# Will this change to a Trainium2 kernel pass its check?

The kernel runs 3 model parts in a row (wan, longf, mobilellm) on the 8 cores of one Trainium2 chip. It is written with Tile and Bass and kept as a source tree under src/, which a build step joins into one file. The check builds it, runs it in the instruction-level simulator with the race detector on, and compares the outputs with a reference. The source before the change passes.

## The change

~~~diff
--- a/src/wan/layer.py
+++ b/src/wan/layer.py
@@ -22,10 +22,11 @@
     k.tc.no_sync_barrier()
     norm1.modulate(k, hT, shift, scale)
     cos, sin = begin.angles(k, wide)
-    memT, ssq = memory.turn(k, k.stream["w_mem"].at(0, 0, D)), k.tile("w_ssq", [1, 640], F32)
+    ssq = k.tile("w_ssq", [1, 640], F32)
     enter("w_kv")
     k.tc.no_sync_barrier()
     kr = kvq.keys(k, hT, cos, sin, ssq)
+    memT = memory.turn(k, k.stream["w_mem"].at(0, 0, D))
     mem_keys = memory.keys(k, memT, ssq)
     sums = kvq.sum_keys(k, ssq)
     k.tc.no_sync_barrier()
~~~

## Review

The change moves memory.turn and its stream lookup from before kvq.keys to after it, and past the enter("w_kv") line. The question here is what src/wan/layer.py does around these lines: which tiles, streams and barriers stand before and after the moved call.

~~~text
$ cat -n src/wan/layer.py | sed -n '1,80p'
1	from src.common.kernel import ALU, F32
2	from src.wan import attn_out, begin, cross, ffn, kvq, memory, modulation, norm1
3	from src.wan.attention import SelfAttention
4	from src.wan.config import D
5	def project(k, enter):
6	    act = modulation.silu(k)
7	    k.tc.no_sync_barrier()
8	    enter("w_start")
9	    raw = begin.load_angles(k)
10	    enter("w_mem")
11	    early = modulation.Slice(k, act, "w_w_mod01", 384)
12	    early.part(0, 0, 12)
13	    sent = early.send()
14	    rows = begin.early_vectors(k)
15	    x = [k.stream[f"w_x{d}"].at(0, 0, D) for d in range(4)]
16	    z = norm1.normalize(k, x)
17	    wide = begin.expand(k, raw)
18	    hT = norm1.turn(k, z)
19	    k.tc.no_sync_barrier()
20	    enter("w_norm")
21	    shift, scale = modulation.first(k, sent)
22	    k.tc.no_sync_barrier()
23	    norm1.modulate(k, hT, shift, scale)
24	    cos, sin = begin.angles(k, wide)
25	    memT, ssq = memory.turn(k, k.stream["w_mem"].at(0, 0, D)), k.tile("w_ssq", [1, 640], F32)
26	    enter("w_kv")
27	    k.tc.no_sync_barrier()
28	    kr = kvq.keys(k, hT, cos, sin, ssq)
29	    mem_keys = memory.keys(k, memT, ssq)
30	    sums = kvq.sum_keys(k, ssq)
31	    k.tc.no_sync_barrier()
32	    got = {}
33	    def finish_keys():
34	        k.tc.no_sync_barrier()
35	        got["rk"] = kvq.norms(k, sums)
36	        got["keys"] = kvq.swap_keys(k, kr, got["rk"])
37	        k.tc.no_sync_barrier()
38	    q, query_sums = kvq.queries(k, hT, cos, sin, finish_keys)
39	    k.tc.no_sync_barrier()
40	    values, xT = kvq.values(k, hT, rows), norm1.own(k, x)
41	    rq = kvq.query_scales(k, query_sums)
42	    v_theirs, arrived = kvq.swap_values(k, values)
43	    attention = SelfAttention(k, q, rq, got["keys"], (values, v_theirs))
44	    mem_values = memory.Values(k, memT, rows)
45	    share = lambda: memory.share(k, mem_keys, mem_values.pay, got["rk"][:, 512:640])
46	    return attention, arrived, xT, modulation.Slice(k, act, "w_w_mod25", 768), mem_values, share
47	def run(k, enter, later):
48	    attention, arrived, xT, late, mem_values, share = project(k, enter)
49	    enter("w_q", arrived)
50	    begin.late_vectors(k)
51	    enter("w_attn", arrived)
52	    got = {}
53	    def spare(i):
54	        if i < 8:
55	            late.part(i // 4 * 384, i % 4 * 3, 3)
56	        else:
57	            mem_values.part(i % 4 * 3, 3)
58	        if i == 7:
59	            got["rows"] = late.send()
60	    attention.run({i: lambda i=i: spare(i) for i in range(12)})
61	    arrived = attention.arrived
62	    passes = attn_out.Passes(k, k.stream["w_w_o"])
63	    mem = share()
64	    passes.add(attention.all[0], 0)
65	    k.tc.no_sync_barrier()
66	    k.columns.turn(k, "w_vec1")
67	    gate, shift2, scale2, gate2 = modulation.rest(k, got["rows"])
68	    for name, g in (("b_o", gate), ("b_down", gate2)):
69	        k.nc.vector.tensor_tensor(k.columns[name], k.columns[name], g, ALU.mult)
70	    x = attn_out.with_bias(k, "w_x_o", xT, "b_o")
71	    k.tc.no_sync_barrier()
72	    passes.add(attention.all[1], 1)
73	    passes.add(attention.all[2], 2, last=True)
74	    enter("w_out", arrived)
75	    k.tc.no_sync_barrier()
76	    x1, low = attn_out.self_out(k, passes, x, gate)
77	    later.load(k)
78	    k.tc.no_sync_barrier()
79	    enter("w_cq", arrived)
80	    x1 = attn_out.with_bias(k, "w_x_co", x1, "b_co")
~~~

Layer.py shows memory.turn(w_mem) and the w_ssq tile ahead of enter("w_kv") at line 26 and kvq.keys at line 28; the changed order puts the turn after the keys. The enter calls name phases such as w_mem, w_norm and w_kv. Where in src/ are the names w_mem, memT, w_ssq and w_kv placed or loaded?

~~~text
$ grep -rnE 'w_mem\b|w_memT|w_mem_|w_ssq|w_kv|"w_norm"|w_memt' src
src/wan/config.py:5:STAGES = ["w_start", "w_mem", "w_norm", "w_kv", "w_q", "w_attn", "w_out", "w_cq", "w_cross", "w_co", "w_norm2", "w_up", "w_down", "w_end"]
src/wan/layer.py:10:    enter("w_mem")
src/wan/layer.py:20:    enter("w_norm")
src/wan/layer.py:25:    memT, ssq = memory.turn(k, k.stream["w_mem"].at(0, 0, D)), k.tile("w_ssq", [1, 640], F32)
src/wan/layer.py:26:    enter("w_kv")
src/wan/kvq.py:38:    rows = k.tile("w_ssq_all", [4, 640], F32)
src/wan/kvq.py:72:    ssq, rows = k.tile("w_ssq_q", [1, 512], F32), k.tile("w_ssq_q_all", [4, 512], F32)
src/wan/plan.py:9:        Need("w_vec0_rows", 256, "w_start", "w_mem"),
src/wan/plan.py:13:        Need("w_z", 8 * D, "w_start", "w_norm"),
src/wan/plan.py:14:        Need("row_stats", 4 * 128, "w_start", "w_norm"),
src/wan/plan.py:15:        *(Need(f"row{i}_{what}", 32, "w_start", "w_norm") for i in (0, 2) for what in ("mean_var", "rstd")),
src/wan/plan.py:16:        *(Need(f"row_low{d}", 32, "w_start", "w_norm") for d in range(2)),
src/wan/plan.py:17:        Need("w_cosn", 512, "w_start", "w_norm"),
src/wan/plan.py:18:        Need("w_sinn", 512, "w_start", "w_norm"),
src/wan/plan.py:19:        Need("w_wide_angles", 2048, "w_start", "w_norm"),
src/wan/plan.py:25:        Need("w_mod01", 96, "w_start", "w_norm"),
src/wan/plan.py:27:        Need("w_memT", 2 * D, "w_mem", "w_attn"),
src/wan/plan.py:28:        Need("w_mem_k", 4 * 384, "w_mem", "w_out"),
src/wan/plan.py:29:        Need("w_mem_sq", 2 * 384, "w_mem", "w_kv"),
src/wan/plan.py:30:        Need("w_ssq", 4 * 640, "w_mem", "w_q"),
src/wan/plan.py:31:        Need("w_hT", 2 * K * 512, "w_norm", "w_q"),
src/wan/plan.py:32:        Need("w_xT", 2 * D, "w_kv", "w_out"),
src/wan/plan.py:33:        Need("w_kg", 2048, "w_kv", "w_q"),
src/wan/plan.py:34:        Need("w_sq", 2048, "w_kv", "w_q"),
src/wan/plan.py:35:        Need("w_t1", 2048, "w_kv", "w_q"),
src/wan/plan.py:36:        Need("w_t2", 2048, "w_kv", "w_q"),
src/wan/plan.py:37:        Need("w_kr", 3072, "w_kv", "w_kv"),
src/wan/plan.py:38:        Need("w_ssq_all", 4 * 640, "w_kv", "w_kv"),
src/wan/plan.py:39:        Need("w_ssq_q", 2048, "w_kv", "w_attn"),
src/wan/plan.py:40:        Need("w_ssq_q_all", 2048, "w_kv", "w_q"),
src/wan/plan.py:41:        Need("w_rq", 32, "w_kv", "w_out"),
src/wan/plan.py:42:        Need("w_rk", 4 * 640, "w_kv", "w_out"),
src/wan/plan.py:43:        Need("w_k_mine", 3072, "w_kv", "w_attn"),
src/wan/plan.py:44:        Need("w_k_theirs", 3072, "w_kv", "w_attn"),
src/wan/plan.py:45:        Need("w_v_mine", 3072, "w_kv", "w_attn"),
src/wan/plan.py:46:        Need("w_v_theirs", 3072, "w_kv", "w_attn"),
src/wan/plan.py:49:        Need("w_q", 3072, "w_kv", "w_attn"),
src/wan/plan.py:51:        Need("w_mem_pay", 1536, "w_attn", "w_cross"),
src/wan/plan.py:52:        Need("w_mem_kv", 8 * 1536, "w_attn", "w_cross"),
src/wan/plan.py:83:    group = lambda name, last: Weight("w_w_" + name, D, [(0, 384, "w_mem")], last, source(name))
(51 lines in all)
~~~

plan.py lists w_memT from w_mem to w_attn. In plan.py, how long do the tiles around w_memT live?

~~~text
$ cat -n src/wan/plan.py | sed -n '1,80p'
1	from concourse import bass
2	from src.common.arena import Need
3	from src.common.attend import unit_needs
4	from src.common.norm import norm_needs
5	from src.common.stream import Weight, even, plain
6	from src.wan.config import D, K, UNITS
7	def needs():
8	    n = [
9	        Need("w_vec0_rows", 256, "w_start", "w_mem"),
10	        Need("w_vec0", 4 * 93, "w_start", "w_cq"),
11	        Need("w_cond_rows", 256, "w_start", "w_start"),
12	        Need("w_rows", 2 * 384, "w_start", "w_attn"),
13	        Need("w_z", 8 * D, "w_start", "w_norm"),
14	        Need("row_stats", 4 * 128, "w_start", "w_norm"),
15	        *(Need(f"row{i}_{what}", 32, "w_start", "w_norm") for i in (0, 2) for what in ("mean_var", "rstd")),
16	        *(Need(f"row_low{d}", 32, "w_start", "w_norm") for d in range(2)),
17	        Need("w_cosn", 512, "w_start", "w_norm"),
18	        Need("w_sinn", 512, "w_start", "w_norm"),
19	        Need("w_wide_angles", 2048, "w_start", "w_norm"),
20	        Need("w_cos", 1024, "w_start", "w_q"),
21	        Need("w_sin", 1024, "w_start", "w_q"),
22	        Need("w_silu", 24, "w_start", "w_attn"),
23	        Need("w_mod_row", 4 * 768, "w_start", "w_attn"),
24	        Need("w_mod_all", 4 * 768, "w_start", "w_attn"),
25	        Need("w_mod01", 96, "w_start", "w_norm"),
26	        Need("w_gain", 4 * 12, "w_start", "w_q"),
27	        Need("w_memT", 2 * D, "w_mem", "w_attn"),
28	        Need("w_mem_k", 4 * 384, "w_mem", "w_out"),
29	        Need("w_mem_sq", 2 * 384, "w_mem", "w_kv"),
30	        Need("w_ssq", 4 * 640, "w_mem", "w_q"),
31	        Need("w_hT", 2 * K * 512, "w_norm", "w_q"),
32	        Need("w_xT", 2 * D, "w_kv", "w_out"),
33	        Need("w_kg", 2048, "w_kv", "w_q"),
34	        Need("w_sq", 2048, "w_kv", "w_q"),
35	        Need("w_t1", 2048, "w_kv", "w_q"),
36	        Need("w_t2", 2048, "w_kv", "w_q"),
37	        Need("w_kr", 3072, "w_kv", "w_kv"),
38	        Need("w_ssq_all", 4 * 640, "w_kv", "w_kv"),
39	        Need("w_ssq_q", 2048, "w_kv", "w_attn"),
40	        Need("w_ssq_q_all", 2048, "w_kv", "w_q"),
41	        Need("w_rq", 32, "w_kv", "w_out"),
42	        Need("w_rk", 4 * 640, "w_kv", "w_out"),
43	        Need("w_k_mine", 3072, "w_kv", "w_attn"),
44	        Need("w_k_theirs", 3072, "w_kv", "w_attn"),
45	        Need("w_v_mine", 3072, "w_kv", "w_attn"),
46	        Need("w_v_theirs", 3072, "w_kv", "w_attn"),
47	        Need("w_vec1_rows", 256, "w_q", "w_out"),
48	        Need("w_vec1", 4 * 72, "w_q", "l_qkv"),
49	        Need("w_q", 3072, "w_kv", "w_attn"),
50	        Need("w_mod25", 192, "w_attn", "l_attn"),
51	        Need("w_mem_pay", 1536, "w_attn", "w_cross"),
52	        Need("w_mem_kv", 8 * 1536, "w_attn", "w_cross"),
53	        Need("w_pT", 2 * 8192, "w_attn", "w_attn"),
54	        Need("w_mix", 3072, "w_attn", "w_out"),
55	        *(Need(f"w_mix_all{i}", 1024, "w_attn", "w_out") for i in range(3)),
56	        Need("w_x_o", 4 * D, "w_attn", "w_out"),
57	        Need("w_x1", 4 * D, "w_out", "w_cq"),
58	        Need("w_x1b", 2 * D, "w_out", "w_cq"),
59	        Need("w_x_co", 4 * D, "w_cq", "w_co"),
60	        Need("w_q2", 2 * D, "w_cq", "w_cross"),
61	        Need("w_q2_sq", 2 * D, "w_cq", "w_cross"),
62	        Need("w_rq2", 32, "w_cq", "w_cross"),
63	        Need("w_p2T", 2 * 2048, "w_cross", "w_cross"),
64	        Need("w_mix2", 2 * D, "w_cross", "w_co"),
65	        Need("w_x2", 4 * D, "w_co", "w_up"),
66	        Need("w_x2b", 2 * D, "w_co", "w_norm2"),
67	        *(Need(f"w_h2_{i}", 1024, "w_norm2", "w_up") for i in range(3)),
68	        Need("w_h2_both", 4 * D, "w_norm2", "w_up"),
69	        Need("w_x_down", 4 * D, "w_up", "l_attn"),
70	        Need("w_hid", 2 * UNITS * 256, "w_up", "l_qkv"),
71	        *(Need(f"w_part{i}", 1536, "w_down", "l_attn") for i in range(2)),
72	        *(Need(f"w_part_in{i}", 1536, "w_down", "l_attn") for i in range(2)),
73	        Need("w_ff", 4 * D, "w_down", "l_attn"),
74	        Need("w_y", D, "w_down", "l_attn"),
75	        Need("w_yT", 2 * D, "w_down", "m_out"),
76	        Need("w_yn", 2 * D, "l_attn", "m_end"),
77	    ]
78	    n += unit_needs("w_s", 2048, "w_attn", "w_attn", Need) + unit_needs("w_s2", 2048, "w_cross", "w_cross", Need)
79	    n += norm_needs("w_n2", K, 128, "w_norm2", "w_norm2", Need)
80	    return n + [x for w in weights(None) for x in w.needs()]
~~~

What do the remaining lines of plan.py declare for the w_mem stream and the groups at line 83, and up to which stage does each stay?

~~~text
$ cat -n src/wan/plan.py | sed -n '80,150p'
80	    return n + [x for w in weights(None) for x in w.needs()]
81	def weights(k):
82	    source = _sources(k) if k else lambda name, *how: None
83	    group = lambda name, last: Weight("w_w_" + name, D, [(0, 384, "w_mem")], last, source(name))
84	    return [Weight("w_w_mod01", D, [(0, 384, "w_start")], "w_norm", source("mod", 384, 0)),
85	            *(Weight(f"w_x{d}", 128, [(0, D, "w_start")], "w_kv", source("x", d)) for d in range(4)),
86	            group("k", "w_kv"), Weight("w_mem", 128, [(0, D, "w_mem")], "w_norm", source("mem"))] + [
87	            group(n, "w_attn" if n == "cv" else "w_kv") for n in ("ck", "q", "v", "cv")] + [
88	            Weight("w_w_mod25", D, [(0, 768, "w_norm")], "w_attn", source("mod", 768, 3072)),
89	            Weight("w_w_o", D, even(D, ["w_norm"] * 4), "w_out", source("o", "rows"), 3),
90	            Weight("w_w_cq", D, even(D, ["w_kv", "w_kv", "w_attn", "w_attn"]), "w_cq", source("cq", "columns")),
91	            Weight("w_w_co", D, even(D, ["w_attn", "w_attn", "w_out", "w_out"]), "w_co", source("co", "rows"), 3),
92	            Weight("w_w_up", D, [(0, 640, "w_out"), (640, 640, "w_out"), (1280, 960, "w_cq")], "w_up", source("up")),
93	            Weight("w_w_down", 2240, even(D, ["w_cq", "w_cq", "w_up", "w_up"]), "l_qkv", source("down"))]
94	def _sources(k):
95	    ins, sync, rank = k.ins, k.nc.sync, k.rank
96	    r = rank.on(sync)
97	    peer = [rank.peer(sync, e) for e in range(4)]
98	    def source(name, how=None, base=0):
99	        if name in ("x", "mem"):
100	            ap = ins["wan_" + name]
101	            return (lambda j, n, lo, width: ap[bass.ds(peer[how] * 128, 128), :]) if name == "x" else plain(ap)
102	        ap = ins["wan_w_" + name]
103	        if name == "mod":
104	            return lambda j, n, lo, width: ap[j * 128:(j + n) * 128, bass.ds(r * how + base, how)]
105	        if how == "rows":
106	            return lambda j, n, lo, width: ap[bass.ds(peer[j // 3] * 384 + j % 3 * 128, n * 128), lo:lo + width]
107	        if how == "columns":
108	            return lambda j, n, lo, width: ap[j * 128:(j + n) * 128, bass.ds(peer[lo // 384] * 384, width)]
109	        return plain(ap)
110	    return source
~~~

plan.py line 86 gives the w_mem weight w_norm as last stage, and the changed turn reads it after enter("w_kv"), a possible read of released bytes; line 27 keeps w_memT to w_attn. In src/common/stream.py, what happens to a weight's bytes and loads once its last stage ends?

~~~text
$ cat -n src/common/stream.py | sed -n '1,80p'
1	from src.common.arena import Need
2	from src.common.kernel import BF16, P, behind
3	RING, PIECE = 16, 3072
4	class Weight:
5	    def __init__(self, name, rows, cuts, last, source, run=99):
6	        self.name, self.rows, self.cuts, self.last, self.source, self.run = name, rows, cuts, last, source, run
7	        self.n, self.tiles = -(-rows // P), {}
8	    def needs(self):
9	        return [Need(f"{self.name}.{lo}", 2 * self.n * width, stage, self.last) for lo, width, stage in self.cuts]
10	    def over(self, lo=0, hi=1 << 30):
11	        return [self.tiles[first] for first, width, _ in self.cuts if first < hi and lo < first + width]
12	    def at(self, j, lo, width):
13	        first, _, _ = next(c for c in self.cuts if c[0] <= lo and lo + width <= c[0] + c[1])
14	        return self.tiles[first][0:min(P, self.rows - P * j), j, lo - first:lo - first + width]
15	def even(columns, stages):
16	    width = columns // len(stages)
17	    assert width * len(stages) == columns
18	    return [(i * width, width, s) for i, s in enumerate(stages)]
19	class Stream:
20	    def __init__(self, k, weights):
21	        self.k, self.weights, self.count = k, {w.name: w for w in weights}, 0
22	        self.after = None
23	        self.ring = [k.tc.alloc_semaphore(f"stream{i}") for i in range(RING)]
24	    def at(self, stage, after=None):
25	        self.after = after
26	        for w in self.weights.values():
27	            for lo, width, when in w.cuts:
28	                if when == stage:
29	                    self._load(w, lo, width)
30	    def _load(self, w, lo, width):
31	        tile = w.tiles[lo] = self.k.tile(f"{w.name}.{lo}", [P, w.n, width], BF16)
32	        step, full = min(w.run, max(1, round(PIECE / (2 * width)))), w.rows // P
33	        pieces = [(tile[:, j:min(j + step, full), :], w.source(j, min(step, full - j), lo, width)) for j in range(0, full, step)]
34	        if w.rows % P:
35	            pieces.append((tile[0:w.rows % P, full:full + 1, :], w.source(full, 1, lo, width)))
36	        self.group(f"{w.name}.{lo}", [(out, src.rearrange("(k p) n -> p k n", p=out.shape[0])) for out, src in pieces], [tile])
37	    def group(self, name, moves, tiles, queue=None):
38	        sem = self.ring[self.count % RING]
39	        self.count += 1
40	        with self.k.tc.tile_critical(name=name, done={(sem, 16 * len(moves)): tiles}):
41	            if self.after is not None:
42	                behind(self.k, self.k.tc.active_crit_inst, self.after, "the stream rests beside an exchange")
43	            for out, src in moves:
44	                (queue or self.k.nc.sync).dma_start(out=out, in_=src).then_inc(sem, 16)
45	    def __getitem__(self, name):
46	        return self.weights[name]
47	def plain(ap):
48	    return lambda j, n, lo, width: ap[j * P:min((j + n) * P, ap.shape[0]), lo:lo + width]
~~~

In src/common/arena.py, how are the bytes of Needs placed from their first and last stages, and can two Needs with stages that do not overlap take the same bytes?

~~~text
$ cat -n src/common/arena.py | sed -n '1,80p'
1	import math
2	import random
3	from concourse import mybir
4	ALIGN = 32
5	class Need:
6	    def __init__(self, name, size, first, last):
7	        self.name, self.size, self.first, self.last = name, -(-size // ALIGN) * ALIGN, first, last
8	def _fit(needs, at, room, top):
9	    placed, offsets = [], {}
10	    for n in needs:
11	        a, b = at[n.first], at[n.last]
12	        busy = sorted((o, o + m.size) for o, m in placed if at[m.first] <= b and a <= at[m.last])
13	        holes, spot = [], 0
14	        for lo, hi in busy + [(room, room)]:
15	            if spot + n.size <= lo:
16	                holes.append((spot, lo))
17	            spot = max(spot, hi)
18	        if not holes:
19	            return None, n
20	        spot = holes[-1][1] - n.size if n.name in top else holes[0][0]
21	        placed.append((spot, n))
22	        offsets[n.name] = spot
23	    return offsets, None
24	def pack(needs, stages, room, tries=3000):
25	    at = {s: i for i, s in enumerate(stages)}
26	    assert len({n.name for n in needs}) == len(needs), sorted(n.name for n in needs)
27	    for i, s in enumerate(stages):
28	        live = sum(n.size for n in needs if at[n.first] <= i <= at[n.last])
29	        assert live <= room, f"{s}: {live} of {room} bytes, largest {[(n.name, n.size) for n in sorted(needs, key=lambda n: -n.size) if at[n.first] <= i <= at[n.last]][:12]}"
30	    stuck = {}
31	    for seed in range(tries):
32	        rng = random.Random(seed)
33	        span = {n.name: at[n.last] - at[n.first] + 1 for n in needs}
34	        weight = {n.name: n.size * (rng.uniform(0.3, 1.7) * span[n.name] ** rng.choice((0, 0.3, 0.6)) if seed else 1.0) for n in needs}
35	        top = {n.name for n in needs if seed % 3 and (span[n.name] > 3 if seed % 3 == 1 else rng.random() < 0.3)}
36	        for name in stuck:
37	            weight[name] *= rng.uniform(0.8, 1 + stuck[name])
38	        offsets, missing = _fit(sorted(needs, key=lambda n: (-weight[n.name], at[n.first], n.name)), at, room, top)
39	        if offsets:
40	            return offsets
41	        stuck[missing.name] = min(stuck.get(missing.name, 0) + 0.2, 4)
42	    raise AssertionError(f"no packing found: {stuck}")
43	class Arena:
44	    def __init__(self, pool, needs, stages, room):
45	        self.pool, self.sizes = pool, {n.name: n.size for n in needs}
46	        self.offsets = pack(needs, stages, room)
47	    def tile(self, name, shape, dtype, bufs=1):
48	        each = math.prod(shape[1:]) * mybir.dt.size(dtype)
49	        each = -(-each // ALIGN) * ALIGN
50	        assert bufs * each <= self.sizes[name], f"{name}: {bufs} x {each} bytes, planned {self.sizes[name]}"
51	        return self.pool.tile(shape, dtype, name=name, tag=name, bufs=bufs, offset=self.offsets[name])
~~~

The bytes of w_mem may pass to a later Need. Which functions in src/ define enter, the arena's placing and the tile lookup k.tile?

~~~text
$ grep -rnE 'def enter|def tile|def at\(|arena|Arena|release|enter\(' src
src/main.py:8:def tile_stack_wan_longf_mobilellm_kernel(tc, ins, outs):
src/wan/layer.py:8:    enter("w_start")
src/wan/layer.py:10:    enter("w_mem")
src/wan/layer.py:20:    enter("w_norm")
src/wan/layer.py:26:    enter("w_kv")
src/wan/layer.py:49:    enter("w_q", arrived)
src/wan/layer.py:51:    enter("w_attn", arrived)
src/wan/layer.py:74:    enter("w_out", arrived)
src/wan/layer.py:79:    enter("w_cq", arrived)
src/wan/layer.py:87:    enter("w_up", arrived)
src/wan/layer.py:91:    enter("w_down", arrived)
src/wan/plan.py:2:from src.common.arena import Need
src/wan/ffn.py:71:    def tiles(self):
src/mobilellm/layer.py:4:    enter("m_qkv")
src/mobilellm/layer.py:7:    enter("m_attn", arrived)
src/mobilellm/layer.py:11:    enter("m_out", arrived)
src/mobilellm/layer.py:14:    enter("m_up", arrived)
src/mobilellm/layer.py:18:    enter("m_down", arrived)
src/mobilellm/plan.py:1:from src.common.arena import Need
src/schedule.py:2:from src.common.arena import Arena, Need
src/schedule.py:35:        sbuf = stack.enter_context(k.tc.sbuf_pool(name="arena", bufs=1))
src/schedule.py:37:        k.arena, k.banks, k.rank, k.columns = Arena(sbuf, needs(), STAGES, ROOM), Banks(psum), Rank(), Columns()
src/common/arena.py:43:class Arena:
src/common/arena.py:47:    def tile(self, name, shape, dtype, bufs=1):
src/common/stream.py:1:from src.common.arena import Need
src/common/stream.py:12:    def at(self, j, lo, width):
src/common/stream.py:24:    def at(self, stage, after=None):
src/common/columns.py:31:    def tile(self, name):
src/common/kernel.py:9:    def tile(self, name, shape, dtype=BF16, bufs=1):
src/common/kernel.py:10:        return self.arena.tile(name, shape, dtype, bufs)
src/longf/layer.py:8:    enter("l_qkv")
src/longf/layer.py:18:    mix = attention.run({0: lambda: enter("l_attn", attention.scored), 2: rows, 5: lambda: store.send(0, 64)})
src/longf/layer.py:20:    enter("l_out", attention.mixed)
src/longf/layer.py:23:    enter("l_up", attention.mixed)
src/longf/layer.py:27:    enter("l_down", attention.mixed)
src/longf/plan.py:1:from src.common.arena import Need
src/longf/qkv.py:12:def tiles(acc, lanes):
src/build.py:3:The modules import each other as usual, by full path: "from src.common.arena import place", "from src.common import arena".
~~~

arena.py line 12 treats bytes as busy only from a Need's first to last stage, so a w_kv Need may be placed on w_mem's bytes. In src/schedule.py, what does enter do, and what ROOM is there?

~~~text
$ cat -n src/schedule.py | sed -n '1,70p'
1	from contextlib import ExitStack
2	from src.common.arena import Arena, Need
3	from src.common.banks import Banks
4	from src.common.columns import Columns
5	from src.common.consts import Consts
6	from src.common.later import Later
7	from src.common.output import LastStore, Store
8	from src.common.rank import Rank
9	from src.common.section import Semaphores
10	from src.common.stream import Stream
11	from src.longf import config as longf_config
12	from src.longf import layer as longf_layer
13	from src.longf import plan as longf_plan
14	from src.longf import qkv as longf_qkv
15	from src.mobilellm import config as mobilellm_config
16	from src.mobilellm import layer as mobilellm_layer
17	from src.mobilellm import plan as mobilellm_plan
18	from src.mobilellm import qkv as mobilellm_qkv
19	from src.wan import config as wan_config
20	from src.wan import layer as wan_layer
21	from src.wan import plan as wan_plan
22	ROOM = 212800
23	STAGES = wan_config.STAGES + longf_config.STAGES + mobilellm_config.STAGES
24	def needs():
25	    own = [
26	        Need("consts32", 2048, "w_start", "w_start"),
27	        Need("consts", 1024, "w_start", "m_end"),
28	        Need("ones32", 512, "w_start", "w_q"),
29	        Need("eye32", 32, "w_start", "w_cq"),
30	        Need("small", 32, "w_start", "m_end"),
31	    ]
32	    return own + wan_plan.needs() + longf_plan.needs() + mobilellm_plan.needs()
33	def run(k):
34	    with ExitStack() as stack:
35	        sbuf = stack.enter_context(k.tc.sbuf_pool(name="arena", bufs=1))
36	        psum = stack.enter_context(k.tc.psum_pool(name="banks", bufs=1))
37	        k.arena, k.banks, k.rank, k.columns = Arena(sbuf, needs(), STAGES, ROOM), Banks(psum), Rank(), Columns()
38	        k.stream = Stream(k, wan_plan.weights(k) + longf_plan.weights(k) + mobilellm_plan.weights(k))
39	        k.sections = Semaphores(k)
40	        k.rank.on(k.nc.gpsimd)
41	        k.consts = Consts(k)
42	        later = Later()
43	        y = wan_layer.run(k, k.stream.at, later)
44	        x = longf_qkv.take(k, y.handed())
45	        y, tiles, first = longf_layer.run(k, k.stream.at, x, later, y)
46	        x = mobilellm_qkv.take(k, y)
47	        second, last = Store(k, 1, "l_yn", 6, 80), LastStore(k, 2, "m_yn", 9, 64)
48	        mobilellm_layer.run(k, k.stream.at, x, later, tiles, first, second, last)
49	        second.write(k.nc.sync)
50	        last.send(0, 64, 64)
51	        last.write(k.nc.sync, k.nc.scalar)
~~~

schedule.py gives ROOM 212800, and enter is k.stream.at. The arena's tiles are placed with a fixed offset through pool.tile. A tile with a fixed offset may cover an older one. Which pages of docs/ explain pool offsets, tags, release and reuse of a tile?

~~~text
$ grep -rnE 'offset=|overlap|released|release' docs
(library or docs, not printed)
~~~

The docs search pointed to docs/trainium-docs/programming-models/02-tile.md, Tile offsets, lines 48 to 61. What does Tile do when a read of an old tile follows a first write to overlapping bytes?

~~~text
$ cat -n docs/trainium-docs/programming-models/02-tile.md | sed -n '28,90p'
(library or docs, not printed)
~~~

02-tile.md shows that a new tile's first write waits for the last use of older tiles on its bytes, so a writer on w_mem's bytes would wait for the moved turn. Beside placement, layer.py line 27 puts a no_sync_barrier between enter("w_kv") and the moved turn. What does the library say that no_sync_barrier orders?

~~~text
$ grep -rnE 'def no_sync_barrier|no_sync_barrier' lib/concourse/tile_rust.pyi
(library or docs, not printed)
~~~

The stub search pointed to lib/concourse/tile_rust.pyi lines 823 and 824. What does the comment above them say the barrier orders?

~~~text
$ cat -n lib/concourse/tile_rust.pyi | sed -n '805,826p'
(library or docs, not printed)
~~~

tile_rust.pyi lines 821 to 823 show that no_sync_barrier, within one basic block, holds later traced code behind earlier traced code on each engine and adds no waits. It has no effect in a tile_critical body, and a strict barrier traced later cancels it for a loop, branch or block() behind that barrier. Open is the byte range of w_mem. Does the check stop on a cycle?

## Verdict

1. The change moves the turn of w_mem behind enter("w_kv"), the barrier at layer.py line 27 and kvq.keys.
2. plan.py line 86 ends w_mem at w_norm, and arena.py line 12 counts it busy only to there. Needs that start at w_kv may lie on its bytes. Before, the turn was traced ahead of every such tile.
3. A read of foreign bytes or a data race is unlikely: 02-tile.md line 48 says a first write waits for the last use of earlier tiles on its bytes.
4. That wait can close a cycle. The stream loads w_w_cq.0 and w_w_cq.384 (plan.py line 90) at enter("w_kv"), ahead of the barrier, and the turn follows it. A load on w_mem's bytes would wait for a turn that the barrier keeps behind it.
5. memory.keys still follows the turn, and w_memT and w_ssq live from w_mem to w_attn and w_q (plan.py lines 27 and 30), so their bytes are not shared with w_kv tiles.
6. Open: the offset of w_mem, as no printed line gives the result of the placement. Overlap with a w_kv tile is likely because that stage is nearly full. Weighed as open, a deadlock at build is likeliest.

Forecast: deadlock.

## The check

~~~text
tile_stack_wan_longf_mobilellm.py: 50 modules, 1853 lines
E   concourse.bass_interp.DeadlockException: Deadlock detected!
E   Tile w_w_cq.384_437 (needed by I-12454, InstRemoteWaitInc from src/common/stream.py:40) is waiting for a slot of tag 'w_w_cq.384' (without tag= or offset=, a tile's tag is its name) of pool 'arena' (bufs=1); live tiles on the bytes of that tag's free slots: w_mem.0_177.
E   If tiles on the same bytes must be live at the same time, give one of them other bytes, for example with offset= or a larger ring window.
Core 0 deadlocked waiting for tile slot w_w_cq.384_437 (space=SB, bytes=1179648, tag=Some("w_w_cq.384_arena_95")) in I-12454
(cores stuck: [0]; every core's waits and its program are in check.log)
1 failed
~~~

## Finding the cause

The check stopped at a cycle in the build: w_w_cq.384 waits for bytes on which w_mem.0 is still live, so the open placement of w_mem did meet a w_kv tile. Does planning w_mem through w_kv keep the two apart and still pack?

The scheduler stops with tile w_w_cq.384 waiting for a slot whose bytes the live tile w_mem.0 holds. Line 86 of src/wan/plan.py plans w_mem only through w_norm, and _fit in src/common/arena.py line 12 therefore lets the w_kv cut of w_w_cq (plan.py line 90) take its bytes. The changed src/wan/layer.py reads w_mem in memory.turn after kvq.keys. The load of w_w_cq.384 is traced in enter("w_kv"), ahead of the no_sync_barrier behind it, and must wait for the last flip of w_mem. That flip is traced behind the barrier, which keeps it behind the load. Each waits for the other. The moved memory.turn line set it off. The cure is to plan w_mem through w_kv, the stage in which it is now read.

~~~diff
--- a/src/wan/plan.py
+++ b/src/wan/plan.py
@@ -83,7 +83,7 @@
     group = lambda name, last: Weight("w_w_" + name, D, [(0, 384, "w_mem")], last, source(name))
     return [Weight("w_w_mod01", D, [(0, 384, "w_start")], "w_norm", source("mod", 384, 0)),
             *(Weight(f"w_x{d}", 128, [(0, D, "w_start")], "w_kv", source("x", d)) for d in range(4)),
-            group("k", "w_kv"), Weight("w_mem", 128, [(0, D, "w_mem")], "w_norm", source("mem"))] + [
+            group("k", "w_kv"), Weight("w_mem", 128, [(0, D, "w_mem")], "w_kv", source("mem"))] + [
             group(n, "w_attn" if n == "cv" else "w_kv") for n in ("ck", "q", "v", "cv")] + [
             Weight("w_w_mod25", D, [(0, 768, "w_norm")], "w_attn", source("mod", 768, 3072)),
             Weight("w_w_o", D, even(D, ["w_norm"] * 4), "w_out", source("o", "rows"), 3),
~~~

The packing likely still finds offsets, since w_mem adds 3072 bytes to w_kv, whose listed Needs leave more than that of the 212800 bytes. With no w_kv tile on the bytes of w_mem the cycle is gone, and the check likely passes.

~~~text
tile_stack_wan_longf_mobilellm.py: 50 modules, 1853 lines
Relative error of output 0 in the simulator: 2.211e-03
Relative error of output 1 in the simulator: 4.350e-03
Relative error of output 2 in the simulator: 5.190e-03
1 passed
~~~

## Why

The changed kernel fails at the build: Tile's scheduler reports w_w_cq.384 waiting for bytes on which w_mem.0 is live. src/wan/plan.py ended w_mem at w_norm, so src/common/arena.py could give its bytes to a tile that starts at w_kv. The load of w_w_cq.384 is traced in enter("w_kv"), ahead of the no_sync_barrier in src/wan/layer.py; the moved memory.turn reads w_mem behind it. With w_mem planned through w_kv, the check passed. That patch also reran the packing, and no run removed the barrier, so its part in the cycle is read from the source, not isolated.

The source before the change and the patched version passed with w_mem's last read traced before the enter of any stage after its planned last one; the version that read it after enter("w_kv") while planned to w_norm deadlocked.

Read before the verdict: src/wan/layer.py:1-80, src/wan/plan.py:1-80, src/wan/plan.py:80-150, src/common/stream.py:1-80, src/common/arena.py:1-80, src/schedule.py:1-70, docs/trainium-docs/programming-models/02-tile.md:28-90, lib/concourse/tile_rust.pyi:805-826.
